# Will this change to a Trainium2 kernel pass its check?

The kernel runs 3 model parts in a row (fnetl, yuan, dsdec) on the 8 cores of one Trainium2 chip. It is written with Tile and Bass and kept as a source tree under src/, which a build step joins into one file. The check builds it, runs it in the instruction-level simulator with the race detector on, and compares the outputs with a reference. The source before the change passes.

## The change

~~~diff
--- a/src/common/kit.py
+++ b/src/common/kit.py
@@ -10,7 +10,7 @@
         self.evacs = 0
     def warm(self, us, bank=7):
         ps = self.ps.take(bank)
-        for _ in range(int(us / 0.22)):
+        for _ in range(int(us / 0.3)):
             self.nc.tensor.matmul(ps[:, :], self.ident[:], self.sb["zeros"][:], start=True, stop=True)
     def evac(self, out, in_, scale=None):
         self.evacs += 1
--- a/src/common/thin_mlp.py
+++ b/src/common/thin_mlp.py
@@ -4,7 +4,7 @@
     return [(b, min(P, half - b)) for b in range(0, half, P)]
 def gate_up(k, shared, w, half, bank):
     ps = k.ps.take(bank)
-    thin.project(k, ps, shared, lambda kt: [w[:, kt, g // 2, (g % 2) * half : (g % 2 + 1) * half] for g in range(GROUPS)])
+    thin.project(k, ps, shared, lambda kt: [w(kt)[:, g // 2, (g % 2) * half : (g % 2 + 1) * half] for g in range(GROUPS)])
     return ps
 def hidden(k, ps, half, rstd, s, hid):
     low, high = slice(0, 64), slice(64, P)
--- a/src/dsdec/config.py
+++ b/src/dsdec/config.py
@@ -10,6 +10,7 @@
 EPS = 1e-6
 SCALE = 0.072168784
 HALF = 342
+EARLY = 4
 PAD = 32
 SHARDS = {
     "dsdec_w_q": (None, SPLIT),
--- a/src/dsdec/finish.py
+++ b/src/dsdec/finish.py
@@ -1,6 +1,6 @@
 from src.common import thin, thin_mlp
 from src.common.types import ALU, GROUPS, P
-from src.dsdec.config import ALL_HEADS, CC, EPS, FIRST, HALF, HEADS, SEQS
+from src.dsdec.config import ALL_HEADS, CC, EARLY, EPS, FIRST, HALF, HEADS, SEQS
 from src.yuan.config import BULK
 def mixed(k, banks):
     nc, drow, cT, mixT = k.nc, k.sb["d.drow"], k.sb["d.cT"], k.sb["d.mixT"]
@@ -27,10 +27,13 @@
     x2, x = k.sb["d.x2"], k.sb["y.y1T"][:, :, BULK:]
     k.nc.vector.tensor_tensor(x2[:], thin.own_sum(k, banks[0]), x, op=ALU.add)
     thin.share(k, x2[:], k.cols["dsdec_g_m own"], ("d.xg", "d.sqt", "d.row"), banks[1])
+def weights(k):
+    first, rest = k.sb["d.wgu0"], k.sb["d.wgu1"]
+    return lambda kt: first[:, kt] if kt < EARLY else rest[:, kt - EARLY]
 def gate_up(k, banks):
     sb = k.sb
     rstd = thin.rstd(k, sb["d.small"], banks[1], EPS)
-    ps = thin_mlp.gate_up(k, sb["land.rows"], sb["d.wgu"], HALF, banks[0])
+    ps = thin_mlp.gate_up(k, sb["land.rows"], weights(k), HALF, banks[0])
     thin_mlp.hidden(k, ps, HALF, rstd, sb["d.s"], sb["d.hid"])
 def down(k, banks):
     sb = k.sb
--- a/src/dsdec/plan.py
+++ b/src/dsdec/plan.py
@@ -2,7 +2,7 @@
 from src.common.steps import STEP
 from src.common.stream import Load, down_parts, gate_up_parts, pieces, tiles
 from src.common.types import BF16, CORES, F32, P
-from src.dsdec.config import CC, HALF, HEADS, KV, LAT, PAD, ROT, ROW, S, SEQS, SI
+from src.dsdec.config import CC, EARLY, HALF, HEADS, KV, LAT, PAD, ROT, ROW, S, SEQS, SI
 BLOCKS = 3
 ROWS = SEQS * PAD
 def bufs():
@@ -25,7 +25,8 @@
         b("uv", (P, CC, HEADS * P), BF16, "sum", "mix"),
         b("turner", (P, P), BF16, "norm1", "query"),
         b("wo", (P, HEADS, 2048), BF16, "query", "mix"),
-        b("wgu", (P, 16, 2, 2 * HALF), BF16, "mix", "end"),
+        b("wgu0", (P, EARLY, 2, 2 * HALF), BF16, "query", "end"),
+        b("wgu1", (P, 16 - EARLY, 2, 2 * HALF), BF16, "mix", "end"),
         b("wd", (P, 2, BLOCKS, 2048), BF16, "mix", "end"),
         b("gc", (SEQS, LAT), BF16, "start", "attend"),
         b("cs", (SEQS, 2, 32), BF16, "start", "attend"),
@@ -81,8 +82,12 @@
     load("wkv", whole("w_kv"), "sum")
     load("uv", heads("w_uv"), "sum")
     cache(2, "query")
-    load("wo", whole("w_o"), "query")
-    load("wgu", lambda t, ins: gate_up_parts(t, ins["dsdec_w_gate"], ins["dsdec_w_up"]), "mix")
+    for half, step in enumerate(("query", "mix")):
+        rows = slice(half * EARLY * P, (EARLY, 16)[half] * P)
+        gate_up = lambda t, ins, rows=rows: gate_up_parts(t, ins["dsdec_w_gate"][rows, :], ins["dsdec_w_up"][rows, :])
+        load(f"wgu{half}", gate_up, step)
+        if half == 0:
+            load("wo", whole("w_o"), step)
     load("wd", lambda t, ins: down_parts(t, ins["dsdec_w_down"], HALF), "mix")
     return out
 
--- a/src/fnetl/mlp.py
+++ b/src/fnetl/mlp.py
@@ -17,8 +17,8 @@
             nc.scalar.activation(out, in_, ACT.Gelu_apprx_tanh, bias=bias)
         yield 1.1
 def down(k, par, banks, send=True):
-    nc, hT, w = k.nc, k.sb["f.hT." + par], k.sb["f.wdn"]
-    part = k.sb["f.part." + par]
+    nc, hT, w, part = k.nc, k.sb["f.hT." + par], k.sb["f.wdn"], k.sb["f.part." + par]
+    held = []
     for j, (first, n) in enumerate(TILES):
         rows = 8 * n
         for h in range(2):
@@ -26,10 +26,18 @@
             for m in range(HK):
                 lhsT = hT[:, m, 8 * first : 8 * first + rows]
                 nc.tensor.matmul(ps[:rows, :], lhsT, w[:, m, h * 512 : (h + 1) * 512], start=m == 0, stop=m == HK - 1)
-            k.evac(part[:rows, j, h * 512 : (h + 1) * 512], ps[:rows, :])
-        if send:
-            scatter(k, par, j)
+            held.append((part[:rows, j, h * 512 : (h + 1) * 512], ps[:rows, :]))
         yield 1.8
+        if j or send:
+            yield from copied(k, par, held, j if send else None)
+    yield from copied(k, par, held, None)
+def copied(k, par, held, tile):
+    if held:
+        while held:
+            k.evac(*held.pop(0))
+        if tile is not None:
+            scatter(k, par, tile)
+        yield 0.01
 def scatter(k, par, j):
     rows = 8 * TILES[j][1]
     part, recv = k.sb["f.part." + par], k.sb["f.recv." + par]
--- a/src/fnetl/norm2.py
+++ b/src/fnetl/norm2.py
@@ -26,9 +26,4 @@
     rows = k.outs[0][:, :].rearrange("(r q two) d -> two r q d", q=HALF, two=2)
     for par in BASE:
         k.nc.sync.dma_start(out=rows[1 if par == "odd" else 0], in_=k.out_landings[par][:, :, :])
-def even(k, banks):
-    run(k, "even", sums(k, "even", banks))
-    yield 1.4
-    store(k, "even")
-    yield 0.1
 
--- a/src/schedule.py
+++ b/src/schedule.py
@@ -1,4 +1,3 @@
-import itertools
 from concourse import bass
 from src.common import exchange, order, setup, vectors
 from src.common.kit import Kit
@@ -33,89 +32,90 @@
     dft.own_rows(k)
     vectors.load_own(k)
     dft.positions(k)
+    vectors.columns(k)
+    vectors.run(k)
 def fnet(k):
     norm1.run(k, dft.features(k))
     k.stream.pump(STEP["norm1"])
-    vectors.columns(k)
     norm1.fold(k, 2)
-    vectors.run(k)
     norm1.residual(k)
     prepare.masks(k)
     prepare.swap(k)
     cache.pads(k)
     cache.rotation(k)
     k.warm(3)
-    fold = prepare.fold(k)
-    order.together(mlp.up(k, "odd", (0, 1, 2, 3)), itertools.islice(fold, 4))
-    order.together(mlp.down(k, "odd", (0, 1, 2, 3)), itertools.islice(fold, 3))
-    order.run(fold)
-    k.stream.pump(STEP["norm2"])
+    order.run(mlp.up(k, "odd", (0, 1, 2, 3)))
+    order.run(mlp.down(k, "odd", (0, 1, 2, 3)))
     order.run(mlp.up(k, "even", FILL))
     norm2.run(k, "odd", norm2.sums(k, "odd", (0, 1)))
     k.filler.add("down.even", mlp.down(k, "even", FILL, send=False))
     k.filler.fill(3.5)
     handover.send(k, (2, 3))
+    order.run(prepare.fold(k))
     k.filler.finish("down.even")
     prepare.tables(k, 0)
-    k.warm(4)
+    k.warm(3)
 def yuan(k):
     qkv.run(k)
     for j in range(3):
         mlp.scatter(k, "even", j)
-    k.stream.pump(STEP["att"])
+    k.stream.pump(STEP["qkv"])
     attend.last_scores(k, 0)
     scored = attend.bulk_scores(k, (4, 5))
     attend.last_mix(k, (1, 2))
     thin_path.project(k, 3)
+    k.stream.pump(STEP["att"])
     order.run(attend.bulk_softmax(k, scored))
     k.nc.scalar.preload_act_table(ACT.Silu)
     k.warm(3)
     k.stream.pump(STEP["o"])
     order.run(attend.bulk_mix(k, scored, (6, 7, 4, 5)))
-    k.filler.add("norm2.even", norm2.even(k, (6, 7)))
     k.filler.add("o.bulk", bulk_o.project(k, FILL))
+    k.filler.fill(1.5)
     thin_path.attended(k, (0, 1))
+    parts = norm2.sums(k, "even", (2, 3))
     k.filler.finish("o.bulk")
-    thin_path.gate_up(k, (2, 3))
+    norm2.run(k, "even", parts)
+    norm2.store(k, "even")
     order.run(cache.turn_up_keys(k, FILL))
+    thin_path.gate_up(k, (0, 1))
     k.stream.pump(STEP["mlp"])
     order.run(cache.turn_cache(k, 0, FILL))
-    thin_path.down(k, (0, 1))
-    k.filler.add("sum.bulk", bulk_o.attended(k, (4, 5, 6)))
-    k.filler.finish("sum.bulk")
-    thin_path.finish(k, (2, 3))
+    thin_path.down(k, (2, 3))
+    order.run(bulk_o.attended(k, (4, 5, 6)))
+    thin_path.finish(k, (0, 1))
 def dsdec(k):
     k.stream.pump(STEP["sum"])
     order.run(cache.turn_cache(k, 1, FILL))
     query.run(k, (0, 1, 2, 3))
     k.stream.pump(STEP["query"])
     order.run(bulk_mlp.token_norms(k, (4, 5)))
+    k.filler.add("gate_up", bulk_mlp.gate_up(k, FILL))
     order.run(cache.turn_cache(k, 2, FILL))
-    k.filler.add("gate_up", bulk_mlp.gate_up(k, FILL))
-    k.filler.fill(2)
     newtoken.run(k, 3)
     dsdec_attend.queries(k, 0)
+    k.filler.fill(2)
     scored = dsdec_attend.scores(k, 1)
     total = dsdec_attend.soften(k, *scored)
-    k.filler.fill(3)
+    k.filler.fill(2)
     dsdec_attend.flip(k, (0, 3))
     dsdec_attend.mix(k, total, 1)
     k.stream.pump(STEP["mix"])
-    k.filler.fill(3)
+    k.filler.fill(6)
     finish.mixed(k, (0, 2, 3))
     finish.project(k, 1)
-    norm2.store(k, "odd")
-    k.filler.fill(4)
+    k.filler.fill(6)
     finish.attended(k, (0, 2))
-    k.filler.fill(5)
+    k.filler.fill(6)
     finish.gate_up(k, (0, 1))
     k.filler.fill(2)
     finish.down(k, (2, 3))
-    norm2.output(k)
-    k.filler.fill(4)
-    finish.output(k, (0, 1))
     k.filler.finish("gate_up")
     k.filler.add("down", bulk_mlp.down(k, FILL))
+    k.filler.fill(2)
+    norm2.store(k, "odd")
+    finish.output(k, (0, 1))
+    norm2.output(k)
     k.filler.finish("down")
     order.run(bulk_mlp.output(k, (4, 5, 6, 7)))
 
--- a/src/yuan/plan.py
+++ b/src/yuan/plan.py
@@ -9,8 +9,8 @@
         return Buf("y." + name, shape, dtype, STEP[born], STEP[dies], landing, on)
     return [
         b("w3", (P, DK, 3, 256), BF16, "norm1", "qkv"),
-        b("whigh", (P, DK, 3, 256), BF16, "norm1", "down"),
-        b("tmp", (P, 2, 768), F32, "up", "down"),
+        b("whigh", (P, DK, 3, 256), BF16, "norm1", "over"),
+        b("tmp", (P, 2, 2, 768), F32, "down", "over"),
         b("cs", (P, 3, 2, P), BF16, "norm1", "over"),
         b("csT", (P, 2, T), F32, "over", "qkv"),
         b("swap", (P, P), BF16, "norm1", "qkv"),
@@ -30,7 +30,7 @@
         b("mixT", (P, HEADS, T), BF16, "att", "mlp"),
         b("wo", (P, HEADS, 2048), BF16, "norm1", "mlp"),
         b("wgu", (P, 2 * DK, 2, 2 * HALF), BF16, "norm1", "end"),
-        b("wd", (P, 2, BLOCKS, 2048), BF16, "norm2", "end"),
+        b("wd", (P, 2, BLOCKS, 2048), BF16, "qkv", "end"),
         b("small", (P, 2), F32, "mlp", "mlp"),
         b("part", (P, 512), BF16, "att", "sum"),
         b("x2", (P, 2, 32), F32, "o", "query"),
@@ -75,6 +75,6 @@
     load("cs", rotary)
     load("wo", lambda t, ins: pieces(t[:], tiles(ins["yuan_w_o"][:, :])))
     load("wgu", lambda t, ins: gate_up_parts(t, ins["yuan_w_gate"], ins["yuan_w_up"]))
-    load("wd", lambda t, ins: down_parts(t, ins["yuan_w_down"], HALF), "norm2")
+    load("wd", lambda t, ins: down_parts(t, ins["yuan_w_down"], HALF), "qkv")
     return out
 
--- a/src/yuan/prepare.py
+++ b/src/yuan/prepare.py
@@ -3,9 +3,10 @@
 def fold(k):
     nc, w3, high, tmp, gain = k.nc, k.sb["y.w3"], k.sb["y.whigh"], k.sb["y.tmp"], k.cols["yuan_g_a"]
     for d in range(DK):
-        low, part = flat(w3[:, d]), tmp[:, d % 2, :]
-        nc.scalar.mul(part, low, gain[:, d : d + 1])
-        nc.vector.scalar_tensor_tensor(low, flat(high[:, d]), gain[:, DK + d : DK + d + 1], part, op0=ALU.mult, op1=ALU.add)
+        low, up = tmp[:, d % 2, 0, :], tmp[:, d % 2, 1, :]
+        nc.scalar.mul(low, flat(w3[:, d]), gain[:, d : d + 1])
+        nc.scalar.mul(up, flat(high[:, d]), gain[:, DK + d : DK + d + 1])
+        nc.gpsimd.tensor_tensor(flat(w3[:, d]), low, up, op=ALU.add)
         yield 0
 def flat(ap):
     return ap.rearrange("p m n -> p (m n)")
--- a/src/yuan/thin_path.py
+++ b/src/yuan/thin_path.py
@@ -17,7 +17,7 @@
 def gate_up(k, banks):
     sb = k.sb
     rstd = thin.rstd(k, sb["y.small"], banks[1], EPS)
-    ps = thin_mlp.gate_up(k, sb["land.rows"], sb["y.wgu"], HALF, banks[0])
+    ps = thin_mlp.gate_up(k, sb["land.rows"], lambda kt: sb["y.wgu"][:, kt], HALF, banks[0])
     thin_mlp.hidden(k, ps, HALF, rstd, sb["y.s"], sb["y.hid"])
 def down(k, banks):
     sb = k.sb
~~~

## Review

The diff moves y.tmp, y.whigh and y.wd between steps, splits d.wgu into d.wgu0 and d.wgu1, and drops the pump of STEP norm2. Where are STEP, pump and the placement of tiles defined, and which lines of src/ name these?

~~~text
$ grep -rnE 'STEP|def pump|whigh|\btmp\b|"norm2"|y\.wd|d\.wgu|gate_up_parts|def place' src
src/schedule.py:5:from src.common.steps import STEP
src/schedule.py:24:        k.stream.pump(STEP["start"])
src/schedule.py:38:    k.stream.pump(STEP["norm1"])
src/schedule.py:52:    k.stream.pump(STEP["norm2"])
src/schedule.py:65:    k.stream.pump(STEP["att"])
src/schedule.py:73:    k.stream.pump(STEP["o"])
src/schedule.py:81:    k.stream.pump(STEP["mlp"])
src/schedule.py:88:    k.stream.pump(STEP["sum"])
src/schedule.py:91:    k.stream.pump(STEP["query"])
src/schedule.py:103:    k.stream.pump(STEP["mix"])
src/common/arena.py:35:def place(bufs):
src/common/stream.py:18:def gate_up_parts(t, gate, up):
src/common/stream.py:29:    def pump(self, step):
src/common/setup.py:3:from src.common.steps import STEP
src/common/setup.py:8:    end = STEP["end"]
src/common/setup.py:11:        Buf("select", (P, len(TILES), HALF), BF16, 0, STEP["o"]),
src/common/steps.py:2:STEP = {name: i for i, name in enumerate(ORDER)}
src/common/vectors.py:3:from src.common.steps import STEP
src/common/vectors.py:23:    end = STEP["end"]
src/common/vectors.py:25:        Buf("vrow", (P, 1024), BF16, 0, STEP["norm1"]),
src/common/vectors.py:26:        Buf("vsel", (P, 5, P), BF16, 0, STEP["norm1"]),
src/common/vectors.py:27:        Buf("vecs", (TOTAL, P), BF16, 0, STEP["norm1"]),
src/common/vectors.py:28:        Buf("vown", (2 * len(OWN), P), BF16, 0, STEP["norm1"]),
src/build.py:181:    def place(name):
src/build.py:201:    Path("lines_" + target.name + ".json").write_text(json.dumps(where))
src/fnetl/plan.py:3:from src.common.steps import STEP
src/fnetl/plan.py:11:        return Buf("f." + name, shape, dtype, STEP[born], STEP[dies], on=on[0], at=on[1])
src/fnetl/plan.py:23:        b("wdn", (P, HK, 1024), BF16, "start", "norm2"),
src/fnetl/plan.py:31:        b("v2", (ROWS, 1024), F32, "norm2", "o"),
src/fnetl/plan.py:32:        b("y", (ROWS, 1024), BF16, "norm2", "gate"),
src/fnetl/plan.py:33:        b("over", (P, 200), F32, "norm2", "over"),
src/fnetl/plan.py:34:        b("diag", (HALF, HALF), F32, "norm2", "over"),
src/fnetl/plan.py:39:            b("hT." + par, (P, HK, TOKENS), BF16, "up", "norm2"),
src/fnetl/plan.py:49:        out.append(Load("f." + buf, parts, STEP["start"]))
src/dsdec/plan.py:2:from src.common.steps import STEP
src/dsdec/plan.py:3:from src.common.stream import Load, down_parts, gate_up_parts, pieces, tiles
src/dsdec/plan.py:10:        return Buf("d." + name, shape, dtype, STEP[born], STEP[dies], landing, on)
src/dsdec/plan.py:68:        out.append(Load("d." + buf, parts, STEP[step]))
src/dsdec/plan.py:85:    load("wgu", lambda t, ins: gate_up_parts(t, ins["dsdec_w_gate"], ins["dsdec_w_up"]), "mix")
src/dsdec/finish.py:33:    ps = thin_mlp.gate_up(k, sb["land.rows"], sb["d.wgu"], HALF, banks[0])
(54 lines in all)
~~~

The last result put the placement of tiles (def place) in src/common/arena.py at line 35, pump in src/common/stream.py line 29, and showed f.hT living from up to norm2 and f.wdn until norm2. How does the arena share bytes between tiles, and with what lifetimes?

~~~text
$ cat -n src/common/arena.py | sed -n '1,80p'
1	import math
2	from dataclasses import dataclass
3	from concourse import mybir
4	SBUF_BYTES = 212_800
5	ALIGN = 64
6	@dataclass
7	class Buf:
8	    name: str
9	    shape: tuple
10	    dtype: object
11	    born: int
12	    dies: int
13	    landing: bool = False
14	    on: str = ""
15	    at: int = 0
16	    offset: int = -1
17	    @property
18	    def bytes(self):
19	        n = mybir.dt.size(self.dtype)
20	        for d in self.shape[1:]:
21	            n *= d
22	        return -(-n // ALIGN) * ALIGN
23	def fit(bufs):
24	    placed = []
25	    for b in bufs:
26	        rivals = sorted((o for o in placed if o.born <= b.dies and b.born <= o.dies), key=lambda o: o.offset)
27	        at = 0
28	        for o in rivals:
29	            if at + b.bytes <= o.offset:
30	                break
31	            at = max(at, o.offset + o.bytes)
32	        b.offset = at
33	        placed.append(b)
34	    return max(b.offset + b.bytes for b in placed)
35	def place(bufs):
36	    own = [b for b in bufs if not b.on]
37	    size = [math.sqrt(b.bytes) * (b.dies - b.born + 2) for b in own]
38	    best, seed = SBUF_BYTES + 1, 1
39	    for attempt in range(400):
40	        keys = []
41	        for s in size:
42	            seed = seed * 1103515245 + 12345 & 0x7FFFFFFF
43	            keys.append(s * (1 + attempt / 200 * (seed / 0x7FFFFFFF - 0.5)))
44	        used = fit([b for _, b in sorted(zip(keys, own), key=lambda x: (-x[0], x[1].name))])
45	        if used <= SBUF_BYTES:
46	            return {b.name: b for b in bufs}
47	        best = min(best, used)
48	    raise AssertionError(f"the buffers do not fit: {best} bytes at best")
49	class Arena:
50	    def __init__(self, pool, bufs):
51	        self.pool, self.plan, self.live = pool, place(bufs), {}
52	    def open(self, name):
53	        if name not in self.live:
54	            b = self.plan[name]
55	            self.live[name] = self.view(b) if b.on else self.pool.tile(list(b.shape), b.dtype, name=name, tag=name, offset=b.offset)
56	        return self.live[name]
57	    def view(self, b):
58	        base, n = self.open(b.on), 1
59	        for d in b.shape[1:]:
60	            n *= d
61	        flat = base[: b.shape[0], b.at : b.at + n]
62	        names = [f"d{i}" for i in range(1, len(b.shape))]
63	        sizes = dict(zip(names[1:], b.shape[2:]))
64	        return flat.rearrange(f"p ({' '.join(names)}) -> p {' '.join(names)}", **sizes)
65	    __getitem__ = open
66	    def landings(self):
67	        return [self.open(b.name)[:] for b in self.plan.values() if b.landing]
~~~

The first grep showed that src/fnetl/plan.py line 11 passes fixed places through at and on. Where do the fnetl tiles lie, and until which step do f.part, f.recv, f.v2, f.y and the diagonal tiles live?

~~~text
$ cat -n src/fnetl/plan.py | sed -n '1,55p'
1	from src.common import vectors
2	from src.common.arena import Buf
3	from src.common.steps import STEP
4	from src.common.stream import Load, pieces, tiles
5	from src.common.types import BF16, F32, P
6	from src.fnetl.config import BASE, DK, HALF, HK, ROWS, T, TI, TILES, TOKENS
7	X1 = {"odd": ("land.bulk0", 0), "even": ("land.bulk0", 3072)}
8	X2 = {"odd": ("land.bulk1", 0), "even": ("land.bulk0", 0)}
9	def bufs():
10	    def b(name, shape, dtype, born, dies, on=("", 0)):
11	        return Buf("f." + name, shape, dtype, STEP[born], STEP[dies], on=on[0], at=on[1])
12	    out = [
13	        b("rows", (ROWS, 2, T), BF16, "start", "dft"),
14	        *(b(f"x{i}", (P, 1024), BF16, "start", "dft") for i in range(TI)),
15	        b("xres", (ROWS, 1024), BF16, "start", "norm1"),
16	        b("tT", (P, TI, 2 * ROWS), BF16, "start", "dft"),
17	        b("aT", (P, DK, 2 * ROWS), BF16, "dft", "dft"),
18	        *(b(f"{n}{i}", (P, 2, 1024), BF16, "start", "dft") for n in ("cosd", "sind") for i in range(DK // 2)),
19	        b("gain1", (ROWS, 1024), BF16, "start", "norm1"),
20	        b("affine2", (ROWS, 2, 1024), BF16, "start", "o"),
21	        b("bias", (ROWS, 1024), F32, "start", "norm1"),
22	        b("wup", (P, DK, 512), BF16, "start", "down"),
23	        b("wdn", (P, HK, 1024), BF16, "start", "norm2"),
24	        b("v", (ROWS, 1024), F32, "norm1", "norm1"),
25	        b("xhat", (ROWS, 1024), BF16, "norm1", "norm1"),
26	        b("res", (ROWS, 1024), F32, "norm1", "o"),
27	        b("src1", (P, 2, DK, HALF), BF16, "norm1", "down"),
28	        b("small", (P, 64), F32, "norm1", "o"),
29	        b("bup", (P, HK), F32, "dft", "down"),
30	        b("shift", (P, DK), BF16, "dft", "norm1"),
31	        b("v2", (ROWS, 1024), F32, "norm2", "o"),
32	        b("y", (ROWS, 1024), BF16, "norm2", "gate"),
33	        b("over", (P, 200), F32, "norm2", "over"),
34	        b("diag", (HALF, HALF), F32, "norm2", "over"),
35	    ]
36	    for par in BASE:
37	        out += [
38	            b("x1T." + par, (P, 8, DK, HALF), BF16, "start", "down", on=X1[par]),
39	            b("hT." + par, (P, HK, TOKENS), BF16, "up", "norm2"),
40	            b("part." + par, (P, len(TILES), 1024), BF16, "down", "att"),
41	            b("recv." + par, (P, len(TILES), 1024), BF16, "start", "over", on=X2[par]),
42	        ]
43	    return out
44	def rows_of(ap, parity):
45	    return ap.rearrange("(r two) d -> two r d", two=2)[parity]
46	def loads():
47	    out = []
48	    def load(buf, parts):
49	        out.append(Load("f." + buf, parts, STEP["start"]))
50	    def own_tables(t, ins):
51	        tables = enumerate((ins["fnetl_cos_t"], ins["fnetl_sin_t"]))
52	        return [
53	            (t[base : base + HALF, i, :], rows_of(table[:, :], 1 if par == "odd" else 0))
54	            for i, table in tables
55	            for par, base in BASE.items()
~~~

For tiles without on, the arena allows shared bytes only when their step ranges are disjoint; views with on share the bytes of their base, and f.recv.even lies in land.bulk0 at element 0. The diff splits norm2.even around the o.bulk filler. Does norm2.sums read f.recv.even when called, and what do run, store and output use?

~~~text
$ cat -n src/fnetl/norm2.py | sed -n '1,34p'
1	from src.common import norms
2	from src.common.types import BF16
3	from src.fnetl.config import BASE, D, EPS, HALF, TILES
4	def own(par):
5	    return slice(BASE[par], BASE[par] + HALF)
6	def sums(k, par, banks):
7	    recv, out = k.sb["f.recv." + par], []
8	    for h, bank in enumerate(banks):
9	        ps = k.ps.take(bank)
10	        for j, (_, n) in enumerate(TILES):
11	            rhs = recv[: 8 * n, j, h * 512 : (h + 1) * 512]
12	            k.nc.tensor.matmul(ps[own(par), :], k.select[: 8 * n, j, :], rhs, start=j == 0, stop=j == len(TILES) - 1)
13	        out.append(ps[own(par), :])
14	    return out
15	def run(k, par, parts):
16	    nc, rows = k.nc, own(par)
17	    v, y, res, small, affine = (k.sb["f." + n] for n in ("v2", "y", "res", "small", "affine2"))
18	    mean, rstd = norms.added_stats(k, v[rows, :], parts, res[rows, :], small[rows, 16:32], EPS)
19	    norms.centered_gain(nc, v[rows, :], v[rows, :], mean, affine[rows, 0, :])
20	    norms.scaled_bias(nc, y[rows, :], v[rows, :], rstd, affine[rows, 1, :])
21	def landings(nc):
22	    return {par: nc.dram_tensor("f_out_" + par, [8, HALF, D], BF16) for par in BASE}
23	def store(k, par):
24	    k.ex.gather(k.out_landings[par][:, :, :], k.sb["f.y"][own(par), :], "R q d -> S R q d")
25	def output(k):
26	    rows = k.outs[0][:, :].rearrange("(r q two) d -> two r q d", q=HALF, two=2)
27	    for par in BASE:
28	        k.nc.sync.dma_start(out=rows[1 if par == "odd" else 0], in_=k.out_landings[par][:, :, :])
29	def even(k, banks):
30	    run(k, "even", sums(k, "even", banks))
31	    yield 1.4
32	    store(k, "even")
33	    yield 0.1
~~~

The recv tile is a view on land.bulk0, and the diff moves bulk_o.project relative to norm2.sums of even. Which landing does bulk_o.project send into?

~~~text
$ cat -n src/yuan/bulk_o.py | sed -n '1,60p'
1	from src.common.types import ACT, CORES, P
2	from src.yuan.config import BULK, HEADS
3	def project(k, banks):
4	    nc, mixT, wo, part = k.nc, k.sb["y.mixT"], k.sb["y.wo"], k.sb["y.partb"]
5	    for m in range(16):
6	        ps = k.ps.next(banks, cols=BULK)
7	        for h in range(HEADS):
8	            nc.tensor.matmul(ps[:, :], wo[:, h, m * P : (m + 1) * P], mixT[:, h, :BULK], start=h == 0, stop=h == HEADS - 1)
9	        k.evac(part[:, m, :], ps[:, :])
10	        yield 0.3
11	    k.ex.scatter(k.sb["y.recvb"][:], part[:], "R p (S m) t -> S p R m t")
12	    yield 0
13	def own_sum(k, recv, m, bank, extra=None):
14	    ps = k.ps.take(bank, cols=BULK)
15	    for r in range(CORES):
16	        k.nc.tensor.matmul(ps[:, :], k.ident[:], recv[:, r, m, :], start=r == 0, stop=extra is None and r == CORES - 1)
17	    if extra is not None:
18	        k.nc.tensor.matmul(ps[:, :], k.ident[:], extra, start=False, stop=True)
19	    return ps
20	def attended(k, banks):
21	    nc, x2T, x2g, sq = k.nc, k.sb["y.x2T"], k.sb["y.x2g"], k.sb["y.sq"]
22	    for m in range(2):
23	        ps = own_sum(k, k.sb["y.recvb"], m, banks[m], k.sb["y.resT"][:, m, :BULK])
24	        gain = k.cols["yuan_g_m own"][:, m : m + 1]
25	        nc.vector.tensor_scalar_mul(x2g[:, m, :], ps[:, :], gain)
26	        nc.scalar.activation(sq[:, m, :], ps[:, :], ACT.Square)
27	        nc.vector.tensor_copy(x2T[:, m, :], ps[:, :])
28	        yield 1.2
29	    sums = k.ps.take(banks[2], cols=BULK, rows=1)
30	    for m in range(2):
31	        nc.tensor.matmul(sums[:, :], k.sb["one_bf"][:], sq[:, m, :], start=m == 0, stop=m == 1)
32	    nc.scalar.copy(k.sb["y.ssrow"][:], sums[:, :])
33	    yield 0.3
34	    k.ex.gather(k.sb["y.ss"][:], k.sb["y.ssrow"][:], "R p t -> S (R p) t")
35	    k.ex.gather(k.sb["y.xall"][:], x2g[:], "R p m t -> S p R m t")
36	    yield 0
~~~

The diff puts the evacuations of PSUM in mlp.down behind the yield of their tile, those of tile 0 behind tile 1 when send is False, and drops both uses of order.together. Which banks and destinations does src/fnetl/mlp.py use for down and scatter?

~~~text
$ cat -n src/fnetl/mlp.py | sed -n '1,60p'
1	from src.common.types import ACT, P
2	from src.fnetl.config import BLOCK, DK, HALF, HK, TILES, TOKENS
3	def by_core(ap):
4	    view = ap.rearrange("p (r q) -> p r q", q=HALF)
5	    return view[:, :, :32].rearrange("p r (j q) -> p r j q", q=BLOCK), view[:, :, 32:]
6	def by_tile(ap):
7	    full = ap[:, : 16 * BLOCK].rearrange("p (j r q) -> p r j q", r=8, q=BLOCK)
8	    return full, ap[:, 16 * BLOCK :].rearrange("p (r q) -> p r q", r=8)
9	def up(k, par, banks):
10	    nc, x1T, hT, w = k.nc, k.sb["f.x1T." + par], k.sb["f.hT." + par], k.sb["f.wup"]
11	    for m in range(HK):
12	        ps = k.ps.next(banks)
13	        for d in range(DK):
14	            nc.tensor.matmul(ps[:, :TOKENS], w[:, d, m * P : (m + 1) * P], x1T[:, :, d, :], start=d == 0, stop=d == DK - 1)
15	        bias = k.sb["f.bup"][:, m : m + 1]
16	        for out, in_ in zip(by_tile(hT[:, m, :]), by_core(ps[:, :TOKENS])):
17	            nc.scalar.activation(out, in_, ACT.Gelu_apprx_tanh, bias=bias)
18	        yield 1.1
19	def down(k, par, banks, send=True):
20	    nc, hT, w = k.nc, k.sb["f.hT." + par], k.sb["f.wdn"]
21	    part = k.sb["f.part." + par]
22	    for j, (first, n) in enumerate(TILES):
23	        rows = 8 * n
24	        for h in range(2):
25	            ps = k.ps.next(banks)
26	            for m in range(HK):
27	                lhsT = hT[:, m, 8 * first : 8 * first + rows]
28	                nc.tensor.matmul(ps[:rows, :], lhsT, w[:, m, h * 512 : (h + 1) * 512], start=m == 0, stop=m == HK - 1)
29	            k.evac(part[:rows, j, h * 512 : (h + 1) * 512], ps[:rows, :])
30	        if send:
31	            scatter(k, par, j)
32	        yield 1.8
33	def scatter(k, par, j):
34	    rows = 8 * TILES[j][1]
35	    part, recv = k.sb["f.part." + par], k.sb["f.recv." + par]
36	    k.ex.scatter(recv[:rows, j, :], part[:rows, j, :], "R (S q) n -> S (R q) n")
~~~

In norm2 lines 6 to 14, calling sums itself issues the matmuls that read f.recv.even; run and store use f.v2 and f.y. bulk_o line 11 scatters y.partb into y.recvb. Down even holds up to four PSUM tiles. On which landing does y.recvb lie, and between which steps do tmp, whigh and wd live?

~~~text
$ cat -n src/yuan/plan.py | sed -n '1,80p'
1	from src.common.arena import Buf
2	from src.common.steps import STEP
3	from src.common.stream import Load, down_parts, gate_up_parts, pieces, tiles
4	from src.common.types import BF16, CORES, F32, P
5	from src.yuan.config import BULK, DK, HALF, HEADS, SLOT, T, TILES
6	BLOCKS = 3
7	def bufs():
8	    def b(name, shape, dtype, born, dies, landing=False, on=""):
9	        return Buf("y." + name, shape, dtype, STEP[born], STEP[dies], landing, on)
10	    return [
11	        b("w3", (P, DK, 3, 256), BF16, "norm1", "qkv"),
12	        b("whigh", (P, DK, 3, 256), BF16, "norm1", "down"),
13	        b("tmp", (P, 2, 768), F32, "up", "down"),
14	        b("cs", (P, 3, 2, P), BF16, "norm1", "over"),
15	        b("csT", (P, 2, T), F32, "over", "qkv"),
16	        b("swap", (P, P), BF16, "norm1", "qkv"),
17	        b("rope", (P, 3, T), F32, "qkv", "o"),
18	        b("plain", (P, 2, T), BF16, "qkv", "qkv"),
19	        b("turned", (P, 2, 2, T), F32, "qkv", "qkv"),
20	        b("in", (P, CORES, SLOT // 2), F32, "start", "o", True),
21	        b("vin", (P, DK, T), BF16, "qkv", "qkv"),
22	        b("qT", (P, HEADS, T), BF16, "qkv", "o"),
23	        b("kT", (P, HEADS, T), BF16, "qkv", "o"),
24	        b("v", (P, 3, HEADS * P), BF16, "qkv", "o"),
25	        b("mask", (P, P + 64), BF16, "norm1", "o"),
26	        b("p", (P, 2, T), F32, "att", "o"),
27	        b("pn", (P, 5, T), BF16, "att", "o"),
28	        b("pT", (P, 2, 4 * P), BF16, "att", "o"),
29	        b("stat", (P, 16), F32, "att", "o"),
30	        b("mixT", (P, HEADS, T), BF16, "att", "mlp"),
31	        b("wo", (P, HEADS, 2048), BF16, "norm1", "mlp"),
32	        b("wgu", (P, 2 * DK, 2, 2 * HALF), BF16, "norm1", "end"),
33	        b("wd", (P, 2, BLOCKS, 2048), BF16, "norm2", "end"),
34	        b("small", (P, 2), F32, "mlp", "mlp"),
35	        b("part", (P, 512), BF16, "att", "sum"),
36	        b("x2", (P, 2, 32), F32, "o", "query"),
37	        b("xg", (P, 2, 32), BF16, "o", "query"),
38	        b("sqt", (P, 2, 32), BF16, "o", "query"),
39	        b("row", (1, 32), F32, "o", "query"),
40	        b("s", (P, HALF), BF16, "mlp", "mlp"),
41	        b("hid", (P, HALF), BF16, "mlp", "mlp"),
42	        b("hidT", (P, BLOCKS, 64), BF16, "mlp", "sum"),
43	        b("resT", (P, 2, T), BF16, "qkv", "sum"),
44	        b("partb", (P, 16, BULK), BF16, "o", "sum"),
45	        b("partd", (P, 16, BULK), BF16, "end", "end"),
46	        b("recvb", (P, CORES, 2, BULK), BF16, "start", "sum", on="land.bulk1"),
47	        b("x2T", (P, 2, BULK), F32, "sum", "end"),
48	        b("x2g", (P, 2, BULK), BF16, "sum", "query"),
49	        b("sq", (P, 2, BULK), BF16, "sum", "sum"),
50	        b("ssrow", (1, BULK), F32, "sum", "query"),
51	        b("ss", (CORES, BULK), F32, "start", "attend", True),
52	        b("xall", (P, CORES, 2, BULK), BF16, "start", "end", on="land.bulk0"),
53	        b("tok", (P, 4), F32, "attend", "attend"),
54	        b("diag", (P, 3, P), F32, "attend", "attend"),
55	        b("r2", (P, BULK), F32, "attend", "end"),
56	        b("gs", (P, 2, 2, BULK), BF16, "attend", "end"),
57	        b("hb", (P, 2 * BLOCKS, BULK), BF16, "attend", "end"),
58	        b("recvd", (P, CORES, 2, BULK), BF16, "start", "end", on="land.bulk1"),
59	        b("y1T", (P, 2, T), BF16, "sum", "end"),
60	        b("rows", (P, 3, 256), BF16, "end", "end"),
61	    ]
62	def loads():
63	    out = []
64	    def load(buf, parts, step="norm1"):
65	        out.append(Load("y." + buf, parts, STEP[step]))
66	    def qkv(half):
67	        rows = slice(half * DK * P, (half + 1) * DK * P)
68	        return lambda t, ins: [(t[:, :, i, :], tiles(ins["yuan_" + n][rows, :])) for i, n in enumerate(("w_q", "w_k", "w_v"))]
69	    def rotary(t, ins):
70	        tables = [(i, ins["yuan_" + n]) for i, n in enumerate(("cos", "sin"))]
71	        full = [(t[:, :2, i, :64], table[: 2 * P, :].rearrange("(t p) f -> p t f", p=P)) for i, table in tables]
72	        return full + [(t[: T - 2 * P, 2, i, :64], table[2 * P :, :]) for i, table in tables]
73	    load("w3", qkv(0))
74	    load("whigh", qkv(1))
75	    load("cs", rotary)
76	    load("wo", lambda t, ins: pieces(t[:], tiles(ins["yuan_w_o"][:, :])))
77	    load("wgu", lambda t, ins: gate_up_parts(t, ins["yuan_w_gate"], ins["yuan_w_up"]))
78	    load("wd", lambda t, ins: down_parts(t, ins["yuan_w_down"], HALF), "norm2")
79	    return out
~~~

y.xall shares land.bulk0 with f.recv.even, y.recvb and y.recvd share land.bulk1, and partd is born at end while f.y dies at gate, with norm2.store odd now after bulk_mlp.down begins. What is the step order?

~~~text
$ grep -rnE . src/common/steps.py
1:ORDER = "start dft norm1 up down norm2 over qkv att o mlp sum query attend mix gate last end".split()
2:STEP = {name: i for i, name in enumerate(ORDER)}
~~~

The order is start to end with gate, last and end as the final three, so f.y dies two steps before y.partd is born. In dsdec, which tiles are born at gate, last or end, and which loads move with the new pump steps and the split of wgu?

~~~text
$ cat -n src/dsdec/plan.py | sed -n '8,87p'
8	def bufs():
9	    def b(name, shape, dtype, born, dies, landing=False, on=""):
10	        return Buf("d." + name, shape, dtype, STEP[born], STEP[dies], landing, on)
11	    late = ("att", "mlp"), ("o", "query"), ("query", "attend")
12	    cache = []
13	    for i, (load, turn) in enumerate(late):
14	        cache += [
15	            b(f"lat{i}", (P, SI, LAT), BF16, load, "attend"),
16	            b(f"rot{i}", (P, SI, ROT), BF16, load, turn),
17	            b(f"latT{i}", (P, CC, S), BF16, turn, "attend"),
18	            b(f"rotT{i}", (ROT, S), BF16, turn, "attend"),
19	        ]
20	    return cache + [
21	        b("wq", (P, 16, HEADS * 192), BF16, "att", "query"),
22	        b("wkv", (P, 16, KV), BF16, "sum", "query"),
23	        b("uk", (P, CC, HEADS * P), BF16, "att", "mlp"),
24	        b("ukT", (P, HEADS, LAT), BF16, "mlp", "query"),
25	        b("uv", (P, CC, HEADS * P), BF16, "sum", "mix"),
26	        b("turner", (P, P), BF16, "norm1", "query"),
27	        b("wo", (P, HEADS, 2048), BF16, "query", "mix"),
28	        b("wgu", (P, 16, 2, 2 * HALF), BF16, "mix", "end"),
29	        b("wd", (P, 2, BLOCKS, 2048), BF16, "mix", "end"),
30	        b("gc", (SEQS, LAT), BF16, "start", "attend"),
31	        b("cs", (SEQS, 2, 32), BF16, "start", "attend"),
32	        b("xg", (P, 2, 32), BF16, "gate", "end"),
33	        b("sqt", (P, 2, 32), BF16, "gate", "end"),
34	        b("row", (1, 32), F32, "gate", "end"),
35	        b("junk", (SEQS, LAT), BF16, "attend", "attend"),
36	        b("small", (P, 16), F32, "query", "end"),
37	        b("qn", (P, P), BF16, "query", "query"),
38	        b("kvn", (P, KV), BF16, "query", "query"),
39	        b("qT", (P, 96), BF16, "query", "query"),
40	        b("qsrc", (32, HEADS, ROW), BF16, "query", "attend"),
41	        b("qrow", (SEQS * 16, ROW), BF16, "start", "attend", True),
42	        b("kvrow", (SEQS, CORES, KV), BF16, "start", "attend", True),
43	        b("newrow", (SEQS, ROW), BF16, "attend", "attend"),
44	        b("kr", (SEQS, 2, 2, 32), F32, "attend", "attend"),
45	        b("newT", (P, CC + 1, 4), BF16, "attend", "attend"),
46	        b("qT5", (P, CC + 1, SEQS, PAD), BF16, "norm1", "attend"),
47	        b("own", (ROWS, SEQS), F32, "norm1", "attend"),
48	        b("p", (ROWS, S), BF16, "attend", "attend"),
49	        b("pT", (P, SI, ROWS), BF16, "attend", "attend"),
50	        b("pown", (ROWS, 4), BF16, "attend", "attend"),
51	        b("pnT", (SEQS, ROWS), BF16, "attend", "attend"),
52	        b("crow", (ROWS, LAT), BF16, "attend", "mix"),
53	        b("drow", (SEQS * 16, LAT), BF16, "start", "mix", True),
54	        b("cT", (P, CC, SEQS * 16), BF16, "mix", "mix"),
55	        b("mixT", (P, HEADS, 32), BF16, "norm1", "mix"),
56	        b("part", (P, 512), BF16, "mix", "end"),
57	        b("x2", (P, 2, 32), F32, "gate", "end"),
58	        b("s", (P, HALF), BF16, "last", "end"),
59	        b("hid", (P, HALF), BF16, "last", "end"),
60	        b("hidT", (P, BLOCKS, 64), BF16, "last", "end"),
61	        b("y", (P, 2, 32), BF16, "last", "end"),
62	        b("rows", (32, 256), BF16, "last", "end"),
63	        b("all", (24, CORES, 256), BF16, "start", "end", True),
64	    ]
65	def loads():
66	    out = []
67	    def load(buf, parts, step):
68	        out.append(Load("d." + buf, parts, STEP[step]))
69	    def cache(b, step):
70	        for name in ("lat", "rot"):
71	            past = f"dsdec_{name}_past"
72	            load(f"{name}{b}", lambda t, ins, past=past: [(t[:], tiles(ins[past][b]))], step)
73	    def heads(name):
74	        return lambda t, ins: [(t[:], ins["dsdec_" + name][:, :, :].rearrange("(k p) h e -> p k (h e)", p=P))]
75	    def whole(name):
76	        return lambda t, ins: pieces(t[:], tiles(ins["dsdec_" + name][:, :]))
77	    load("uk", heads("w_uk"), "att")
78	    load("wq", whole("w_q"), "att")
79	    cache(0, "att")
80	    cache(1, "o")
81	    load("wkv", whole("w_kv"), "sum")
82	    load("uv", heads("w_uv"), "sum")
83	    cache(2, "query")
84	    load("wo", whole("w_o"), "query")
85	    load("wgu", lambda t, ins: gate_up_parts(t, ins["dsdec_w_gate"], ins["dsdec_w_up"]), "mix")
86	    load("wd", lambda t, ins: down_parts(t, ins["dsdec_w_down"], HALF), "mix")
87	    return out
~~~

The dsdec tiles s, hid, hidT, y and rows are born at last, so f.y (dies gate) may share bytes with them or with y.partd; norm2.store odd now follows the use of d.s and d.hid. The dsdec loads of step att are still pumped with STEP att, which now comes after the new pump of qkv. How does src/common/exchange.py count the reordered sends?

~~~text
$ cat -n src/common/exchange.py | sed -n '1,80p'
1	from contextlib import contextmanager
2	from src.common.types import ALL
3	SEMS = 40
4	class Exchange:
5	    def __init__(self, cc):
6	        self.cc, self.free = cc, list(cc.sems)
7	    def gather(self, dst, src, pattern):
8	        self.send([(dst, src)], repeat=pattern)
9	    def scatter(self, dst, src, pattern):
10	        self.send([(dst, src)], rearrange=pattern)
11	    def send(self, pairs, **pattern):
12	        arrived = self.free.pop(0)
13	        inc = sum(self.cc.remote_dma_broadcast_einops(dst, src, remote_sem=arrived, **pattern) for dst, src in pairs)
14	        self.cc.wait_inc(arrived, inc, acquire=[dst for dst, _ in pairs])
15	@contextmanager
16	def opened(tc, landings):
17	    with tc.collective(replica_groups=ALL, sems=SEMS, shared_outs=landings) as cc:
18	        yield Exchange(cc)
~~~

Every send pops its own semaphore in exchange.py lines 12 to 14, so counts cannot mix. Down even, seen in mlp.py, will hold four PSUM tiles from banks FILL, while sums even holds banks 2 and 3. What is FILL, and what do take and next do?

~~~text
$ grep -rnE 'FILL =|def (take|next|fill|finish|add|ready|run|step)\b|filler|PsumBank|self\.(turn|used|last|count|tiles|pool)|BULK =|BULK,|^TILES|^HEADS|BULK\b.*=' src/common
src/common/arena.py:51:        self.pool, self.plan, self.live = pool, place(bufs), {}
src/common/arena.py:55:            self.live[name] = self.view(b) if b.on else self.pool.tile(list(b.shape), b.dtype, name=name, tag=name, offset=b.offset)
src/common/banks.py:4:        self.pool, self.serial, self.turns = pool, 0, {}
src/common/banks.py:5:    def take(self, bank, cols=512, dtype=F32, rows=P, banks=1):
src/common/banks.py:9:        return self.pool.tile([rows, cols], dtype, name=name, tag=name, offset=bank * BANK)
src/common/banks.py:11:        turn = self.turns[banks] = self.turns.get(banks, -1) + 1
src/common/banks.py:13:    def next(self, banks, **kw):
src/common/stream.py:27:        self.kit, self.loads, self.turn = kit, list(loads), 0
src/common/stream.py:36:            with kit.tc.tile_critical(name=f"stream_{self.turn}", done=done):
src/common/stream.py:38:                    sem = self.ring[self.turn % RING]
src/common/stream.py:39:                    self.turn += 1
src/common/order.py:5:    def add(self, name, job):
src/common/order.py:7:    def fill(self, us):
src/common/order.py:15:    def finish(self, name):
src/common/order.py:18:def run(job):
src/common/setup.py:22:def run(k):
src/common/vectors.py:76:def run(k):
~~~

src/common showed no FILL value; banks.py line 9 opens a pool tile at bank times BANK. What is FILL, and which lines open partd, whigh, w3 and d.hid?

~~~text
$ grep -rnE '^FILL|filler = |\.fill\(|y\.partd|y\.w3|f\.y"|^TILES|^BULK|^T, |^HEADS|^BLOCK|tile_pool|^RING|d\.hid"|^def mix|opened\(|open\(' src
src/schedule.py:14:FILL = (4, 5, 6, 7)
src/schedule.py:20:        k.bass, k.filler = bass, order.Filler()
src/schedule.py:25:        with exchange.opened(tc, landings) as k.ex, tc.manual_schedule():
src/schedule.py:56:    k.filler.fill(3.5)
src/schedule.py:95:    k.filler.fill(2)
src/schedule.py:100:    k.filler.fill(3)
src/schedule.py:104:    k.filler.fill(3)
src/schedule.py:108:    k.filler.fill(4)
src/schedule.py:110:    k.filler.fill(5)
src/schedule.py:112:    k.filler.fill(2)
src/schedule.py:115:    k.filler.fill(4)
src/common/arena.py:52:    def open(self, name):
src/common/arena.py:58:        base, n = self.open(b.on), 1
src/common/arena.py:67:        return [self.open(b.name)[:] for b in self.plan.values() if b.landing]
src/common/stream.py:2:RING = 24
src/common/order.py:17:            self.fill(0.01)
src/common/exchange.py:16:def opened(tc, landings):
src/fnetl/handover.py:5:    nc, y, src, small = k.nc, k.sb["f.y"], k.sb["f.over"], k.sb["f.small"]
src/fnetl/config.py:2:T, D, HID = 640, 1024, 4096
src/fnetl/config.py:11:BLOCK = 16
src/fnetl/config.py:12:TILES = [(0, 16), (16, 16), (32, 8)]
src/fnetl/norm2.py:24:    k.ex.gather(k.out_landings[par][:, :, :], k.sb["f.y"][own(par), :], "R q d -> S R q d")
src/dsdec/plan.py:6:BLOCKS = 3
src/dsdec/finish.py:5:def mixed(k, banks):
src/dsdec/finish.py:34:    thin_mlp.hidden(k, ps, HALF, rstd, sb["d.s"], sb["d.hid"])
src/dsdec/finish.py:37:    thin_mlp.turn_hidden(k, sb["d.hid"], sb["d.hidT"], HALF, banks[0])
src/dsdec/attend.py:58:def mix(k, total, bank):
src/yuan/bulk_mlp.py:41:    nc, wd, hb, part = k.nc, k.sb["y.wd"], k.sb["y.hb"], k.sb["y.partd"]
src/yuan/config.py:2:T, D, HEADS, E = 320, 2048, 2, 128
src/yuan/config.py:5:BULK = 288
src/yuan/config.py:9:TILES = [(0, 128), (128, 128), (256, 64)]
src/yuan/plan.py:6:BLOCKS = 3
src/yuan/prepare.py:4:    nc, w3, high, tmp, gain = k.nc, k.sb["y.w3"], k.sb["y.whigh"], k.sb["y.tmp"], k.cols["yuan_g_a"]
src/yuan/attend.py:11:def mix(k, out, pT, blocks, h):
src/yuan/qkv.py:16:    w3 = k.sb["y.w3"]
src/yuan/qkv.py:31:    w3, vin, v = k.sb["y.w3"], k.sb["y.vin"], k.sb["y.v"]
~~~

FILL is (4, 5, 6, 7), so the four PSUM tiles that down even holds take four different banks, and the schedule is manual. The lines did not show the order.py bodies or the address of f.y against late tiles. Does the changed kernel pass the check with that hazard left open?

## Verdict

1. The change defers evacuations in mlp.down, splits d.wgu, moves fold, norm2 even, wd and the store of odd.
2. PSUM: down even holds at most four tiles before copied runs; FILL (schedule.py:14) has four banks, and TILES has three entries. handover.send gets banks 2 and 3. Closed for bank reuse.
3. Landing: f.recv.even and y.xall share land.bulk0. norm2.sums now stands before finish("o.bulk"). If fill(1.5) leaves part of the sixteen blocks, as their yields of 0.3 suggest, the last matmuls of bulk_o.project follow the reads on the tensor engine, and the scatter at bulk_o.py:11 follows them. A peer gathers xall (line 35) after own_sum has used that scatter. Likely closed; the order.py bodies were not read.
4. Semaphores: exchange.py:12 pops a fresh semaphore for each send. Closed.
5. Lifetimes: tmp and whigh die at over, and fold stands before prepare.tables. f.v2 and f.res die at o; norm2.run even stands before the tiles of mlp are used. wd is loaded by the new pump of qkv. wgu0 is born at query, where its load is pumped. Memory is likely sufficient.
6. Weightiest and open: f.y dies at gate, yet store odd now follows use of d.s, d.hid (born last) and the start of y.partd (born end). arena.py:26 permits shared bytes, but the placement search was not worked out. A failure would be a deadlock; a pass is judged more likely.

Forecast: passes.

## The check

~~~text
tile_stack_fnetl_yuan_dsdec.py: 38 modules, 1606 lines
Relative error of output 0 in the simulator: 2.918e-03
Relative error of output 1 in the simulator: 5.867e-03
Relative error of output 2 in the simulator: 6.548e-03
1 passed
~~~

## What the pass rests on

The check passed, so the open hazard of f.y did not fire. The deferred copies of down even rest on four banks in FILL. Where does lib/concourse treat the offset of a pool tile?

~~~text
$ grep -rnE 'waiting for tile slot|released|overlap|already been released|stale|def tile\(|offset: ' lib/concourse
(library or docs, not printed)
~~~

The kernel passed with FILL of four banks. next in src/common/banks.py chooses the bank for each tile of down. In which cycle does it turn, and is the name or tag of each tile distinct?

~~~text
$ cat -n src/common/banks.py | sed -n '1,20p'
1	from src.common.types import BANK, BF16, F32, P
2	class Banks:
3	    def __init__(self, pool):
4	        self.pool, self.serial, self.turns = pool, 0, {}
5	    def take(self, bank, cols=512, dtype=F32, rows=P, banks=1):
6	        assert cols * (4 if dtype == F32 else 2) <= BANK * banks
7	        self.serial += 1
8	        name = f"ps{bank}_{self.serial}"
9	        return self.pool.tile([rows, cols], dtype, name=name, tag=name, offset=bank * BANK)
10	    def ring(self, *banks):
11	        turn = self.turns[banks] = self.turns.get(banks, -1) + 1
12	        return banks[turn % len(banks)]
13	    def next(self, banks, **kw):
14	        return self.take(self.ring(*banks), **kw)
15	    def flip(self, banks, cols=1024, rows=P):
16	        return self.take(self.ring(*banks), cols=cols, dtype=BF16, rows=rows)
~~~

next turns through the given banks in a ring and each tile has a serial name at a fixed offset; the grep pointed to lib/concourse/tile_rust.pyi lines 111 to 128. What does its text say of a tile opened at an offset that an earlier tile still holds?

~~~text
$ cat -n lib/concourse/tile_rust.pyi | sed -n '108,185p'
(library or docs, not printed)
~~~

The stub lines did not show how an occupied offset is treated. banks.py shows that a ring of three banks gives the fourth tile the bank of the first. Does the check stop the kernel when down even holds four tiles on three banks?

mlp.down for even skips copied after tile 0, because send is False, so the four PSUM tiles of tiles 0 and 1 are held through fill(3.5) and handover.send. The four banks of FILL guard this: each held tile has its own bank. With banks 4, 5 and 6 the fourth tile takes bank 4 while the first is unread. Its matmuls then wait for a release by an evacuation that is emitted later, behind handover and fold work, so the build should likely find a cycle of tile slots.

~~~diff
--- a/src/schedule.py
+++ b/src/schedule.py
@@ -48,7 +48,7 @@
     order.run(mlp.down(k, "odd", (0, 1, 2, 3)))
     order.run(mlp.up(k, "even", FILL))
     norm2.run(k, "odd", norm2.sums(k, "odd", (0, 1)))
-    k.filler.add("down.even", mlp.down(k, "even", FILL, send=False))
+    k.filler.add("down.even", mlp.down(k, "even", FILL[:3], send=False))
     k.filler.fill(3.5)
     handover.send(k, (2, 3))
     order.run(prepare.fold(k))
~~~

Deadlock at the build: Tile's scheduler likely reports a matmul of down even waiting for the slot in bank 4, which the evacuation of the first held PSUM tile has yet to release.

~~~text
tile_stack_fnetl_yuan_dsdec.py: 38 modules, 1606 lines
E   concourse.bass_interp.DeadlockException: Deadlock detected!
E   Tile ps4_42_673 (needed by I-674, InstMatmult from src/fnetl/mlp.py:28) is waiting for a slot of tag 'ps4_42' (without tag= or offset=, a tile's tag is its name) of pool 'banks' (bufs=1); live tiles on the bytes of that tag's free slots: ps4_39_658.
E   If tiles on the same bytes must be live at the same time, give one of them other bytes, for example with offset= or a larger ring window.
Core 0 deadlocked waiting for tile slot ps4_42_673 (space=PSUM, bytes=262144, tag=Some("ps4_42_banks_98")) in I-674
(cores stuck: [0]; every core's waits and its program are in check.log)
1 failed
~~~

## Why

In the changed src/fnetl/mlp.py, down for even skips copied after tile 0, because j is 0 and send is False, so the matmuls of tile 1 are emitted before any evacuation and four PSUM tiles are held. FILL in src/schedule.py lists four banks and next in src/common/banks.py turns through them, so each held tile has its own bank, and that version passed. With FILL[:3] the build stopped in a deadlock: ps4_42_673, needed by the matmul at mlp.py:28, waited for bytes on which ps4_39_658 was live. No run isolates the order on land.bulk0 or the later store of f.y for odd. In these runs down for even passed on four banks, both with immediate evacuations and with deferred ones, while the deferred form on three banks deadlocked at the build.

Read before the verdict: src/common/arena.py:1-80, src/fnetl/plan.py:1-55, src/fnetl/norm2.py:1-34, src/yuan/bulk_o.py:1-60, src/fnetl/mlp.py:1-60, src/yuan/plan.py:1-80, src/dsdec/plan.py:8-87, src/common/exchange.py:1-80.
